# Will this change to a Trainium2 kernel pass its check?

The kernel runs 3 model parts in a row (fastc, vitl, phimoe) on the 8 cores of one Trainium2 chip. It is written with Tile and Bass and kept as a source tree under src/, which a build step joins into one file. The check builds it, runs it in the instruction-level simulator with the race detector on, and compares the outputs with a reference. The source before the change passes.

## The change

~~~diff
--- a/src/common/attention.py
+++ b/src/common/attention.py
@@ -10,10 +10,6 @@
     def play(self, order):
         emit = {"m": self.max, "r": self.minus, "e": self.weigh, "v": self.mix}
         for c in order.replace(" ", ""):
-            if c == "w":
-                self.m.pe.wait(self.pair_free[0])
-                idle_matmul(self.m, self.m.arena.bank(0))
-                continue
             self.warm = c == "M"
             emit[c.lower()](*next(self.left[c.lower()]))
         assert all(next(rest, None) is None for rest in self.left.values())
--- a/src/fastc/plan.py
+++ b/src/fastc/plan.py
@@ -1,5 +1,5 @@
 ROW_TILES = ((0, 1), (2,), (3,), (4, 5), (6,), (7,), (8,), (9,))
 ORDER = (
-    "MMMMM r M" + "e m e r m e m e" + "e m v e v r m e m e" + "e m v e v r e m e" * 4 + "e e v v r w e e" + "e e w v v w e e" + "w v w v"
+    "MMMMM r M" + "e m e r m e m e" + "e m v e v r m e m e" + "e m v e v r e m e" * 4 + "e e v v r e e" + "e e v v e e" + "v v"
 )
 
--- a/src/phimoe/prepare.py
+++ b/src/phimoe/prepare.py
@@ -24,14 +24,14 @@
 def turn_keys(m, h):
     nc, pe, act = m.nc, m.pe, m.act
     with section(m, "ph_keys") as done:
-        for j in range(4):
-            ps = m.arena.bank16(j)
+        for j, b in enumerate((0, 1, 4, 5)):
+            ps = m.arena.bank16(b)
             for n in range(8):
                 t = nc.tensor.transpose(ps[:, n * 128 : n * 128 + 128], h.keys[:, 4 * j + n // 2, n % 2, :], m.const.ident[:, :])
             act.wait(pe.did(t))
             t = act.did(nc.scalar.copy(out=h.keys[:, 4 * j : 4 * j + 4, :, :].rearrange("p b t k -> p (b t k)"), in_=ps))
-            done.at(t, h.keys, m.arena.pairs[j // 2])
-        done.pe = [h.keys, m.const.ident, *m.arena.pairs[0:2]]
+            done.at(t, h.keys, m.arena.pairs[b // 2])
+        done.pe = [h.keys, m.const.ident, m.arena.pairs[0], m.arena.pairs[2]]
 def prepare(m, h):
     with section(m, "ph_prepare") as done:
         Constants(m, h).mask(m, h)
--- a/src/vitl/plan.py
+++ b/src/vitl/plan.py
@@ -1,2 +1,2 @@
-ORDER = "MMM r M" + "e m e r e m e" + "e m v e v r e m e" * 5 + "e e v v w r e w e" + "e e w v v w e w e" + "ww v w v w"
+ORDER = "MMM r M" + "e m e r e m e" + "e m v e v r e m e" * 5 + "e e v v r e e" + "e e v v e e" + "v v"
 
--- a/src/vitl/project.py
+++ b/src/vitl/project.py
@@ -21,7 +21,7 @@
         add_row(m, ps, v.b_o[:, cols], 0, 128)
         y0 = slice(cols.start % 512, (cols.stop - 1) % 512 + 1)
         nc.tensor.matmul(ps, lhsT=m.const.ident[:, :], rhs=v.xr[:, y0], start=False, stop=False)
-    keep_warm(m, 7)
+    keep_warm(m, 2)
     turner.flip(lambda k: v.mix_got[:, k, :], 8)
     mixT = turner.plain(v.mixT[:, :, :], 8)
     for c, (ps, cols) in enumerate(x):
~~~

## Review

The change removes idle matmuls from two attention orders, moves turn_keys from banks 2 and 3 to 4 and 5 for its last two chunks, and shortens keep_warm in vitl. What does the attention player do with pair_free, and who waits there?

~~~text
$ cat -n src/common/attention.py | sed -n '1,80p'
1	from src.common.engines import Banks
2	from src.common.names import ACT, ALU, AXIS_X
3	from src.common.warm import idle_matmul
4	class Attention:
5	    def __init__(self, m, scale, maxes, rows, exps, mixes, rinv, tops):
6	        self.m, self.scale, self.rinv, self.tops, self.read = m, scale, rinv, tops, {}
7	        self.left = {"m": iter(maxes), "r": iter(rows), "e": iter(exps), "v": iter(mixes)}
8	        self.pair_free, self.turn, self.top, self.row, self.exp, self.mixed = [None, None], 0, {}, [], {}, {}
9	        self.ring, self.norm = Banks(m, (4, 5, 6)), None
10	    def play(self, order):
11	        emit = {"m": self.max, "r": self.minus, "e": self.weigh, "v": self.mix}
12	        for c in order.replace(" ", ""):
13	            if c == "w":
14	                self.m.pe.wait(self.pair_free[0])
15	                idle_matmul(self.m, self.m.arena.bank(0))
16	                continue
17	            self.warm = c == "M"
18	            emit[c.lower()](*next(self.left[c.lower()]))
19	        assert all(next(rest, None) is None for rest in self.left.values())
20	    def max(self, q, pieces, width, tile, part, parts):
21	        nc, pe, dve, p = self.m.nc, self.m.pe, self.m.dve, self.turn % 2
22	        self.turn += 1
23	        ps = self.m.arena.pairs[p][:, :, :].rearrange("p b c -> p (b c)")
24	        for _ in range(width // 320 * self.warm):
25	            idle_matmul(self.m, self.m.arena.bank(7))
26	        pe.wait(self.pair_free[p])
27	        for c, keys in pieces:
28	            last = nc.tensor.matmul(ps[:, c : c + keys.shape[1]], lhsT=q, rhs=keys, start=True, stop=True)
29	        dve.wait(pe.did(last))
30	        top = self.tops[:, tile % 4, 64:65]
31	        if part is None:
32	            dve.wait(self.read.get(tile - 4))
33	        t = self.pair_free[p] = dve.did(nc.vector.tensor_reduce(out=top if part is None else part, in_=ps[:, 0:width], axis=AXIS_X, op=ALU.max))
34	        if parts is not None:
35	            dve.wait(t, self.read.get(tile - 4))
36	            t = dve.did(nc.vector.tensor_reduce(out=top, in_=parts, axis=AXIS_X, op=ALU.max))
37	        self.top[tile] = t
38	    def minus(self, tiles, out):
39	        nc, pe, act = self.m.nc, self.m.pe, self.m.act
40	        b = self.ring.take()
41	        ps = self.m.arena.bank(b)[:, 0 : 128 * len(tiles)]
42	        for a, tile in enumerate(tiles):
43	            pe.wait(self.top[tile])
44	            last = nc.tensor.matmul(ps[:, 128 * a : 128 * a + 128], lhsT=self.tops[:, tile % 4, :], rhs=self.m.const.minus[:, :], start=True, stop=True)
45	        t = pe.did(last)
46	        self.read.update(dict.fromkeys(tiles, t))
47	        act.wait(t)
48	        self.row.append(act.did(nc.scalar.copy(out=out, in_=ps[64:65, :])))
49	        self.ring.give(b, self.row[-1])
50	    def weigh(self, window, pieces, width, out, row):
51	        nc, pe, act = self.m.nc, self.m.pe, self.m.act
52	        b = self.ring.take()
53	        ps = self.m.arena.bank(b)
54	        pe.wait(self.row[row])
55	        for c, keys, q in pieces:
56	            last = nc.tensor.matmul(ps[:, c : c + q.shape[1]], lhsT=keys, rhs=q, start=True, stop=True)
57	        act.wait(pe.did(last), self.mixed.get(window - 2))
58	        t = act.did(nc.scalar.activation(out=out, in_=ps[:, 0:width], func=ACT.Exp, scale=self.scale))
59	        self.exp[window] = t
60	        self.ring.give(b, t)
61	    def mix(self, window, column, pieces, end):
62	        nc, pe, dve = self.m.nc, self.m.pe, self.m.dve
63	        ps = self.m.arena.bank(7)
64	        pe.wait(self.exp[window], self.norm)
65	        for k, (weights, values) in enumerate(pieces):
66	            last = nc.tensor.matmul(ps[:, column : column + 65], lhsT=weights, rhs=values, start=k == 0, stop=k == len(pieces) - 1)
67	        t = self.mixed[window] = pe.did(last)
68	        if end:
69	            rows, send, groups = end
70	            got = ps[0:rows, 0 : groups * 65].rearrange("p (s c) -> p s c", c=65)
71	            rinv = self.rinv[0:rows, 0:groups].unsqueeze(2)
72	            dve.wait(t)
73	            dve.wait(dve.did(nc.vector.reciprocal(rinv, got[:, :, 64:65])))
74	            self.norm = dve.did(nc.vector.tensor_tensor(out=send, in0=got[:, :, 0:64], in1=rinv.to_broadcast([rows, groups, 64]), op=ALU.mult))
~~~

The change moves the turn_keys banks from 0 to 3 to banks 0, 1, 4 and 5. What does the rest of src/phimoe/prepare.py place in banks?

~~~text
$ cat -n src/phimoe/prepare.py | sed -n '1,80p'
1	from src.common.engines import section
2	from src.common.names import ALU
3	from src.phimoe.config import OWN
4	class Constants:
5	    def __init__(self, m, h):
6	        nc, dve, pool, c = m.nc, m.dve, m.pool, m.const
7	        g, r = nc.vector, h.cols.n - 2
8	        cos, sin = h.cols.cols[:, r : r + 1], h.cols.cols[:, r + 1 : r + 2]
9	        pool.did(nc.gpsimd.tensor_copy(out=h.ident32[:, :], in_=c.ident[:, :]))
10	        for t, value in ((h.avg, 1 / 1024), (h.root, 1.0)):
11	            pool.did(nc.gpsimd.memset(t[:, :], value))
12	        dve.did(g.memset(h.ones[:, :], 1.0))
13	        for j in range(4):
14	            self.tiles = dve.did(g.tensor_copy(out=h.tiles16[:, j, :], in_=c.ident[0:OWN, 0:OWN]))
15	        dve.wait(h.cols.turn(m, 5))
16	        dve.wait(dve.did(g.tensor_scalar(h.rot[:, :], c.ident[:, :], cos, None, ALU.mult)))
17	        dve.did(g.tensor_scalar(h.rot[0:64, 64:128], c.ident[0:64, 0:64], sin[0:64, :], None, ALU.mult))
18	        dve.did(g.tensor_scalar(h.rot[64:128, 0:64], c.minus[64:128, 64:128], sin[64:128, :], None, ALU.mult))
19	    def mask(self, m, h):
20	        nc, pe, dve, ps = m.nc, m.pe, m.dve, m.arena.bank(4)[0:64, 0:OWN]
21	        pe.wait(self.tiles)
22	        dve.wait(pe.did(nc.tensor.matmul(ps, lhsT=h.tiles16[:, :, :].rearrange("b h c -> b (h c)"), rhs=m.const.ident[0:OWN, 0:OWN], start=True, stop=True)))
23	        dve.did(nc.vector.tensor_scalar(h.mask[:, :], ps, 1.0, 1e30, ALU.subtract, ALU.mult))
24	def turn_keys(m, h):
25	    nc, pe, act = m.nc, m.pe, m.act
26	    with section(m, "ph_keys") as done:
27	        for j in range(4):
28	            ps = m.arena.bank16(j)
29	            for n in range(8):
30	                t = nc.tensor.transpose(ps[:, n * 128 : n * 128 + 128], h.keys[:, 4 * j + n // 2, n % 2, :], m.const.ident[:, :])
31	            act.wait(pe.did(t))
32	            t = act.did(nc.scalar.copy(out=h.keys[:, 4 * j : 4 * j + 4, :, :].rearrange("p b t k -> p (b t k)"), in_=ps))
33	            done.at(t, h.keys, m.arena.pairs[j // 2])
34	        done.pe = [h.keys, m.const.ident, *m.arena.pairs[0:2]]
35	def prepare(m, h):
36	    with section(m, "ph_prepare") as done:
37	        Constants(m, h).mask(m, h)
38	        done.pe = [h.cols.rows, h.tiles16, m.const.ident, m.arena.pairs[2]]
39	        done.dve = [h.ones, h.cols.cols, h.mask, h.rot, h.tiles16, m.const.ident, m.const.minus, m.arena.pairs[2]]
40	        done.pool = [h.ident32, h.avg, h.root, m.const.ident]
~~~

The player handled w by waiting on pair_free[0] and writing bank 0, and after the change a w would reach the emit table without a key. Which orders in src/ exist, and do other ones hold a w?

~~~text
$ grep -rnE 'ORDER|\.play\(|Attention\(|MMM' src
src/vitl/plan.py:1:ORDER = "MMM r M" + "e m e r e m e" + "e m v e v r e m e" * 5 + "e e v v w r e w e" + "e e w v v w e w e" + "ww v w v w"
src/vitl/attend.py:5:from src.vitl.plan import ORDER
src/vitl/attend.py:26:        a = Attention(m, 0.125, *items(m, v), v.rinv, m.const.tops)
src/vitl/attend.py:27:        a.play(ORDER)
src/fastc/plan.py:2:ORDER = (
src/fastc/plan.py:3:    "MMMMM r M" + "e m e r m e m e" + "e m v e v r m e m e" + "e m v e v r e m e" * 4 + "e e v v r w e e" + "e e w v v w e e" + "w v w v"
src/fastc/attend.py:6:from src.fastc.plan import ORDER, ROW_TILES
src/fastc/attend.py:37:        a = Attention(m, 0.125, *items(m, f), f.rinv, m.const.tops)
src/fastc/attend.py:38:        a.play(ORDER)
~~~

Orders in src/ exist for vitl and fastc, and both lose each w while keeping m, r, e and v in the same sequence, so no w reaches emit. prepare.py showed turn_keys filling done.at and done.pe lists inside section. How does section turn these lists into orders, and what do Banks, did and wait do?

~~~text
$ cat -n src/common/engines.py | sed -n '1,80p'
1	from contextlib import contextmanager
2	class Line:
3	    def __init__(self, sem, engine):
4	        self.engine, self.sem, self.n, self.seen = engine, sem, 0, {}
5	    def did(self, ins):
6	        ins.then_inc(self.sem, 1)
7	        self.n += 1
8	        return self, self.n
9	    def wait(self, *ticks):
10	        for tick in ticks:
11	            if tick is None:
12	                continue
13	            line, n = tick
14	            if self.seen.get(line, 0) < n:
15	                self.engine.wait_ge(line.sem, n)
16	                self.seen[line] = n
17	    def now(self):
18	        return self, self.n
19	class Done:
20	    def __init__(self):
21	        self.pe, self.act, self.dve, self.pool, self.more = [], [], [], [], {}
22	    def at(self, tick, *tensors):
23	        line, n = tick
24	        self.more.setdefault((line.sem, n), []).extend(tensors)
25	@contextmanager
26	def section(m, name):
27	    lines = {"pe": m.pe, "act": m.act, "dve": m.dve, "pool": m.pool}
28	    for line in lines.values():
29	        line.n, line.seen = 0, {}
30	    done, table = Done(), {}
31	    with m.tc.tile_critical(name=name, done=table):
32	        yield done
33	        for key, line in lines.items():
34	            tensors = getattr(done, key)
35	            assert line.n > 0 or not tensors, (name, key)
36	            if line.n:
37	                table.setdefault((line.sem, line.n), []).extend(whole(t) for t in tensors)
38	        for key, tensors in done.more.items():
39	            table.setdefault(key, []).extend(whole(t) for t in tensors)
40	def whole(t):
41	    return t[(slice(None),) * len(t.shape)]
42	class Banks:
43	    def __init__(self, m, banks):
44	        self.m, self.banks, self.turn, self.free = m, banks, 0, {}
45	    def take(self):
46	        b = self.banks[self.turn % len(self.banks)]
47	        self.turn += 1
48	        self.m.pe.wait(self.free.get(b))
49	        return b
50	    def give(self, b, tick):
51	        self.free[b] = tick
~~~

The diff shortens keep_warm in src/vitl/project.py from 7 to 2, and attention.py imports idle_matmul from src/common/warm.py. Does keep_warm produce any count that another engine waits on?

~~~text
$ cat -n src/common/warm.py | sed -n '1,20p'
1	def idle_matmul(m, out):
2	    pick = m.const.pick[:, :, :].rearrange("p j c -> p (j c)")
3	    return m.nc.tensor.matmul(out, lhsT=m.const.ident[:, :], rhs=pick[:, 0:512], start=True, stop=True)
4	def stay_warm(m, n, free=None, bank=0):
5	    m.pe.wait(free)
6	    keep_warm(m, n - 1, bank)
7	    m.pe.did(idle_matmul(m, m.arena.bank(bank)))
8	def keep_warm(m, n, bank=0):
9	    for _ in range(n):
10	        idle_matmul(m, m.arena.bank(bank))
~~~

Where is turn_keys called?

~~~text
$ grep -rnE 'turn_keys|prepare\(|attend\(|project\(|turn_bias|to_owners|last_to_all|leave\(|tile_critical' src
src/vitl/project.py:8:def turn_bias(m, v):
src/vitl/project.py:33:def project(m, v, h):
src/vitl/project.py:55:def last_to_all(m, h, cc):
src/vitl/attend.py:24:def attend(m, v):
src/vitl/attend.py:35:def to_owners(v):
src/schedule.py:14:from src.phimoe.prepare import prepare, turn_keys
src/schedule.py:23:from src.vitl.project import last_to_all, project, turn_bias
src/schedule.py:36:        fc_attend.attend(m, f)
src/schedule.py:37:        cc.send(fc_attend.to_owners(f))
src/schedule.py:48:        turn_keys(m, h)
src/schedule.py:52:    turn_bias(m, v)
src/schedule.py:59:        vl_attend.attend(m, v)
src/schedule.py:60:        cc.send(vl_attend.to_owners(v))
src/schedule.py:62:    prepare(m, h)
src/schedule.py:66:        project(m, v, h)
src/schedule.py:67:        last_to_all(m, h, cc)
src/schedule.py:81:        ph_attend.attend(m, h, own)
src/schedule.py:88:        leave(m, h, own)
src/common/engines.py:31:    with m.tc.tile_critical(name=name, done=table):
src/phimoe/leave.py:4:def leave(m, h, own):
src/phimoe/prepare.py:24:def turn_keys(m, h):
src/phimoe/prepare.py:35:def prepare(m, h):
src/phimoe/attend.py:59:def attend(m, h, own):
src/fastc/conv.py:7:def project(m, f, done, key, w, hT, order, bank):
src/fastc/conv.py:64:        xn = project(m, f, done, "b_o", f.wo, turned_mix, in_turn(4), 4)
src/fastc/conv.py:91:        project(m, f, done, "b_pw2", f.pw2, turned_dw, range(4), 0)
src/fastc/attend.py:27:def attend(m, f):
src/fastc/attend.py:45:def to_owners(f):
src/fastc/qkv.py:15:        def project(g, i, hT):
src/fastc/qkv.py:43:        project(0, 0, hT0)
src/fastc/qkv.py:45:        project(0, 1, hT0)
src/fastc/qkv.py:48:            project(1, i, hT1)
~~~

In which order does schedule.py trace the sections around turn_keys?

~~~text
$ cat -n src/schedule.py | sed -n '1,80p'
1	from src.common.exchange import aside, in_written_order, on_core_0, opened
2	from src.common.names import BF16, SP
3	from src.common.stream import Stream
4	from src.fastc import attend as fc_attend
5	from src.fastc.conv import conv
6	from src.fastc.config import EPS
7	from src.fastc.ffn import ffn, then_norm
8	from src.fastc.final import second_group, then_out, to_next, to_rows, turn_out
9	from src.fastc.qkv import queries_keys, to_heads, values, values_to_heads
10	from src.fastc.start import Meanwhile, load_small, start
11	from src.fastc.state import Fastc
12	from src.phimoe import attend as ph_attend
13	from src.phimoe.leave import leave, mix_to_all, y2_of_all
14	from src.phimoe.prepare import prepare, turn_keys
15	from src.phimoe.rows import shares_to_all
16	from src.phimoe.state import Phimoe
17	from src.vitl import attend as vl_attend
18	from src.vitl.config import PIECES
19	from src.vitl.enter import enter
20	from src.vitl.fold import Fold, fold_bias_now
21	from src.vitl.last import last_mlp
22	from src.vitl.mlp import Own, rest
23	from src.vitl.project import last_to_all, project, turn_bias
24	from src.vitl.state import Vitl
25	def fastc(m, f, v, h, stream):
26	    start(m, f, stream)
27	    ffn(m, f, f.xin, "f1", f.f1up, f.f1down, Meanwhile(m, f), then_norm(m, f, EPS), 3)
28	    with opened(m, [f.qT[0:64, :], f.kT[0:64, :]], 2) as cc:
29	        queries_keys(m, f)
30	        cc.send(*to_heads(f))
31	    with opened(m, [f.V[:, :, 0:64]], 3, "values") as cc:
32	        values(m, f)
33	        cc.send(*values_to_heads(f))
34	    stream.start(4, 5, 6, 7, behind=(f.kT, f.V))
35	    with opened(m, [f.mix_got[0:84, :, :]], 1) as cc:
36	        fc_attend.attend(m, f)
37	        cc.send(fc_attend.to_owners(f))
38	    load_small(m, f, v, h)
39	    stream.start(8, 9, behind=(f.mix_got,))
40	    with opened(m, [c[:, :, :, :] for c in v.c_all], 2) as cc:
41	        conv(m, f)
42	        stream.start(10, 11)
43	        ffn(m, f, f.x, "f2", f.f2up, f.f2down, Fold(m, v), then_out(m, f), 5, now=(0,))
44	        turn_out(m, f, 0)
45	        cc.send(to_next(f, v, 0))
46	        second_group(m, f)
47	        fold_bias_now(m, v)
48	        turn_keys(m, h)
49	        turn_out(m, f, 1)
50	        cc.send(to_next(f, v, 1))
51	def vitl(m, f, v, h, stream, y0_all):
52	    turn_bias(m, v)
53	    enter(m, v)
54	    stream.start(12, behind=v.c_all)
55	    aside(m, (), *to_rows(f, y0_all))
56	    stream.start(13, 14)
57	    v.load_late(m, y0_all)
58	    with opened(m, [v.mix_got[:, :, :]], 1) as cc:
59	        vl_attend.attend(m, v)
60	        cc.send(vl_attend.to_owners(v))
61	    m.nc.sync.dma_start(out=m.outs[0][:, :], in_=y0_all[:, :])
62	    prepare(m, h)
63	    stream.start(16, behind=(v.mix_got,))
64	    own = Own(m, v)
65	    with opened(m, [h.last_got[:, :, :]], 1, "last") as cc:
66	        project(m, v, h)
67	        last_to_all(m, h, cc)
68	    with opened(m, [h.shares[:, :, :]], 1) as cc:
69	        last_mlp(m, v, h, own)
70	        cc.send(shares_to_all(h))
71	    stream.start(17, 15, 18, behind=(h.shares,))
72	    return own
73	def phimoe(m, v, h, own):
74	    store = m.nc.sync.dma_start
75	    rows = m.outs[1][:, :].rearrange("(r p) f -> p r f", p=128)
76	    def y1_out(i):
77	        cols = slice(PIECES[i][0], PIECES[i][0] + PIECES[i][1])
78	        store(out=rows[:, 0, cols], in_=v.y1[i][:, :])
79	        store(out=rows[:, 1:8, cols], in_=h.y1_all[i][:, 1:8, :])
80	    with opened(m, [h.mix_all[:, :, :]], 1) as cc:
~~~

The earlier grep named src/fastc/attend.py as a player of the fastc order. What do its done lists claim for pairs and pick once the w matmuls are gone?

~~~text
$ cat -n src/fastc/attend.py | sed -n '1,55p'
1	from src.common.attention import Attention
2	from src.common.engines import section
3	from src.common.exchange import swap
4	from src.common.warm import keep_warm, stay_warm
5	from src.fastc.config import GROUPS, HALO, OWN, ROWS, WINDOW
6	from src.fastc.plan import ORDER, ROW_TILES
7	def items(m, f):
8	    maxes, exps, mixes = [], [], []
9	    for i in range(10):
10	        q = f.qT[:, HALO + 128 * i : HALO + 128 * i + 128]
11	        for c in range(2):
12	            keys = [(0, f.kT[:, 640 * c : 640 * c + 512]), (512, f.kT[:, 640 * c + 512 : 640 * c + 640])]
13	            maxes.append((q, keys, 640, i, f.part[:, i, c : c + 1], f.part[:, i, :] if c else None))
14	    rows = [(ts, f.qT[64:65, HALO + 128 * ts[0] : HALO + 128 * ts[-1] + 128]) for ts in ROW_TILES]
15	    tiles = [f.kT[:, OWN * r : OWN * r + 128] for r in range(8)] + [f.rest[:, j, :] for j in range(2)]
16	    for r in range(8):
17	        PT, q = f.PT[r % 2], f.qT[:, OWN * r : OWN * r + WINDOW]
18	        for first in (0, 3, 6, 9):
19	            ks = range(first, min(first + 3, 10))
20	            n = len(ks) * WINDOW
21	            exps.append((r, [(WINDOW * a, tiles[k], q) for a, k in enumerate(ks)], n, PT[:, WINDOW * first : WINDOW * first + n], r))
22	        for g in range(GROUPS):
23	            at = [WINDOW * k + ROWS * g for k in range(10)]
24	            pieces = [(PT[:, c : c + 128], f.V[:, k, 0:65]) for k, c in enumerate(at)]
25	            mixes.append((r, 65 * g, pieces, (ROWS, f.mix_send[:, r, :, :], GROUPS) if g else None))
26	    return maxes, rows, exps, mixes
27	def attend(m, f):
28	    nc, pool = m.nc, m.pool
29	    with section(m, "fc_attend") as done:
30	        by_core = f.kT[:, :].rearrange("p (r t) -> p r t", t=OWN)
31	        for j in range(2):
32	            rest = pool.did(nc.gpsimd.tensor_copy(out=f.rest[:, j, :].rearrange("p (r t) -> p r t", t=16), in_=by_core[:, :, 128 + 16 * j : 144 + 16 * j]))
33	        for PT in f.PT:
34	            zero = pool.did(nc.gpsimd.memset(PT[:, 10 * WINDOW :], 0.0))
35	        keep_warm(m, 13)
36	        m.pe.wait(rest, zero)
37	        a = Attention(m, 0.125, *items(m, f), f.rinv, m.const.tops)
38	        a.play(ORDER)
39	        stay_warm(m, 12, a.pair_free[0])
40	        m.act.did(nc.scalar.activation(out=f.rinv[:, 3:4], in_=m.const.half[0:ROWS, 0:1], func=m.fn.Silu))
41	        done.pe = [f.qT, f.kT, f.rest, f.V, m.const.tops, m.const.minus, m.const.ident, m.const.pick, *f.PT, *m.arena.pairs]
42	        done.act = [f.qT, f.rinv, m.const.half, *f.PT, *m.arena.pairs[2:]]
43	        done.dve = [f.part, m.const.tops, f.rinv, f.mix_send, m.arena.pairs[0], m.arena.pairs[1], m.arena.pairs[3]]
44	        done.pool = [f.kT, f.rest, *f.PT]
45	def to_owners(f):
46	    return swap(f.mix_got[0:ROWS, :, :].rearrange("p g (r c) -> p g r c", c=64), f.mix_send[:, :, :, :], "R p S g c -> S p g R c")
~~~

schedule.py traces second_group before turn_keys and turn_out on both sides of it. What pair 2 accesses and lists do turn_out and second_group hold?

~~~text
$ cat -n src/fastc/final.py | sed -n '1,80p'
1	from src.common.engines import section
2	from src.common.exchange import to_all
3	from src.common.names import ALU
4	from src.common.warm import keep_warm
5	from src.fastc.config import EPS, HALO, ROWS
6	from src.fastc.ffn import join
7	from src.vitl.config import EPS as NEXT_EPS
8	def then_out(m, f):
9	    nc, dve = m.nc, m.dve
10	    def tail(done, g, tick):
11	        f.norm.part(m, g, 0, f.x[:, g, :], tick)
12	        dve.wait(f.norm.measure(m, g, EPS))
13	        mean, root = f.norm.rows_of(g)
14	        dve.wait(dve.did(nc.vector.scalar_tensor_tensor(f.x[:, g, :], f.x[:, g, :], mean, f.bc["g_out"][:, :], ALU.subtract, ALU.mult)))
15	        made = dve.did(nc.vector.scalar_tensor_tensor(f.y0[g][:, :], f.x[:, g, :], root, f.bc["b_out"][:, :], ALU.mult, ALU.add))
16	        done.at(f.norm.norm(m, g, f.y0[g][:, :], NEXT_EPS, made), f.norm.xn[g], f.y0[g], *f.bc.values())
17	    return tail
18	def turn_out(m, f, g):
19	    with section(m, "turn_out") as done:
20	        keep_warm(m, 4 if g else 1)
21	        ps = m.arena.bank16(6 + g)[:, 0:512].rearrange("p (k t) -> p k t", t=128)
22	        for k in range(4):
23	            t = m.nc.tensor.transpose(ps[:, k, :], f.norm.xn[g][:, k:512:4], m.const.ident[:, :])
24	        m.act.wait(m.pe.did(t))
25	        own = slice(HALO, ROWS) if g == 0 else slice(0, ROWS - HALO)
26	        m.act.did(m.nc.scalar.copy(out=f.cT[g][:, :, :], in_=ps[:, :, own]))
27	        done.pe = [f.norm.xn[g], m.const.ident, m.const.pick, m.arena.pairs[0], m.arena.pairs[3]]
28	        done.act = [f.cT[g], m.arena.pairs[3]]
29	def second_group(m, f):
30	    with section(m, "second_group") as done:
31	        join(m, f, done, f.x, 1, None, then_out(m, f))
32	        done.dve = [f.x, *f.norm.own()]
33	        done.pool = [f.norm.rstd, f.norm.mv, m.const.half]
34	def to_next(f, v, g):
35	    return to_all(v.c_all[g][:, :, :, :].rearrange("p r k t -> p r (k t)"), f.cT[g][:, :, :].rearrange("p k t -> p (k t)"), "R p f -> S p R f")
36	def to_rows(f, y0_all):
37	    rows = y0_all[:, :].rearrange("(r g p) f -> g r p f", g=2, p=80)
38	    return to_all(rows[0], f.y0[0][HALO:ROWS, :], "R p f -> S R p f"), to_all(rows[1], f.y0[1][0:80, :], "R p f -> S R p f")
~~~

schedule.py traces ffn f2 with Fold before turn_keys. Which banks does ffn write, which engines read them, and do its lists cover the last read?

~~~text
$ cat -n src/fastc/ffn.py | sed -n '1,80p'
1	from src.common.consts import add_row
2	from src.common.engines import Banks, section
3	from src.common.names import ACT, ALU
4	from src.common.norms import Turner, in_turn
5	from src.common.warm import keep_warm
6	from src.fastc.config import GROUPS, HIDDEN, ROWS
7	def add_bias(m, out, rows, r, n):
8	    return m.nc.tensor.matmul(out, lhsT=rows[:, :], rhs=m.const.ident[:, r : r + 1].to_broadcast([128, n]), start=False, stop=True)
9	def up_tiles(m, f, up, tag, hT, banks):
10	    nc, pe, act, ticks = m.nc, m.pe, m.act, []
11	    for t in range(16):
12	        b, w, c = banks.take(), up[t * len(up) // 16], (t // 4 * 512 + t % 4) % (HIDDEN // len(up))
13	        ps = m.arena.bank(b)[:, 0 : GROUPS * ROWS].rearrange("p (g t) -> p g t", g=GROUPS)
14	        for i, k in enumerate(in_turn(4)):
15	            pe.wait(hT[0][k], hT[1][k])
16	            last = nc.tensor.matmul(ps, lhsT=w[:, k, c : c + 509 : 4], rhs=f.hT[:, :, k, :], start=i == 0, stop=i == 3)
17	        act.wait(pe.did(last))
18	        ticks.append(act.did(nc.scalar.activation(out=f.hid[:, :, t, :], in_=ps, func=ACT.Silu, bias=f.b_up(tag, t))))
19	        banks.give(b, ticks[t])
20	    return ticks
21	def ffn(m, f, x, tag, up, down, meanwhile, tail, warm, now=(0, 1)):
22	    nc, pe, act, s = m.nc, m.pe, m.act, f.norm
23	    rows, columns = 16 // len(down), f.early if tag == "f1" else f.late
24	    row, at = f.row("b_" + tag + "down")
25	    with section(m, "ffn_" + tag) as done:
26	        turner, hT = Turner(m, done, f.hT, ROWS), []
27	        for g in range(GROUPS):
28	            turner.flip(lambda k: s.xn[g][:, 128 * k : 128 * k + 128], 4)
29	            done.at(pe.now(), s.xn[g])
30	            if g == 0:
31	                meanwhile.before()
32	            keep_warm(m, 3 if g else warm, 3)
33	            hT.append(turner.scaled(f.hT[:, g, :, :], 4, lambda k: f.cols("g_" + tag, k), lambda k: f.cols("b_" + tag, k), alone=g == 0))
34	        meanwhile.emit()
35	        hid = up_tiles(m, f, up, tag, hT, Banks(m, (0, 1, 2, 3)))
36	        meanwhile.later(hid[1])
37	        done.at(pe.now(), f.hT, m.arena.pairs[0], m.arena.pairs[1])
38	        done.at(act.now(), m.arena.pairs[0], m.arena.pairs[1])
39	        for g in range(GROUPS):
40	            ps = m.arena.bank(4 + g)[0:ROWS, :]
41	            add_row(m, ps, row, at, ROWS)
42	            for k in range(16):
43	                pe.wait(hid[k])
44	                last = nc.tensor.matmul(ps, lhsT=f.hid[:, g, k, :], rhs=down[k // rows][:, k % rows, :], start=False, stop=k == 15)
45	            made = pe.did(last)
46	            if g in now:
47	                join(m, f, done, x, g, made, tail)
48	            if g == 0:
49	                meanwhile.between()
50	        meanwhile.end()
51	        done.pe += [*up, *down, f.rows, m.const.ident, m.const.pick, f.hid, m.arena.pairs[2]]
52	        done.act += [columns.cols, f.hid, f.b_ups]
53	        done.dve += [f.x, *s.own(), columns.cols]
54	        done.pool += [s.rstd, s.mv, m.const.half]
55	        meanwhile.last(done)
56	def join(m, f, done, x, g, made, tail):
57	    m.dve.wait(made)
58	    old, home = (x[g][:, :], x[g]) if isinstance(x, list) else (x[:, g, :], x)
59	    t = m.dve.did(m.nc.vector.scalar_tensor_tensor(f.x[:, g, :], m.arena.bank(4 + g)[0:ROWS, :], 0.5, old, ALU.mult, ALU.add))
60	    done.at(t, m.arena.pairs[2], home)
61	    tail(done, g, t)
62	def then_norm(m, f, eps):
63	    def tail(done, g, tick):
64	        done.at(f.norm.norm(m, g, f.x[:, g, :], eps, tick), f.norm.xn[g])
65	    return tail
~~~

schedule.py traces fold_bias_now directly before turn_keys, and the old turn_keys shared pair 1 with banks 2 and 3 there. What does the fold do, and what does it list?

~~~text
$ cat -n src/vitl/fold.py | sed -n '1,60p'
1	from src.common.engines import section
2	from src.common.names import ALU
3	class Fold:
4	    def __init__(self, m, v):
5	        self.m, self.v = m, v
6	    def before(self):
7	        pass
8	    def emit(self):
9	        m, v, nc, dve = self.m, self.v, self.m.nc, self.m.dve
10	        t = dve.did(nc.vector.tensor_copy(out=v.gain[:, :], in_=v.gb16[:, 0, :]))
11	        three = lambda t: t.rearrange("p (j c) -> p j c", j=3)
12	        for k in range(4):
13	            dve.wait(t)
14	            dve.wait(dve.did(nc.vector.tensor_scalar(three(v.low[:, :]), v.raw[:, k:24:8, :], v.gain[:, k : k + 1], None, ALU.mult)))
15	            t = dve.did(nc.vector.scalar_tensor_tensor(three(v.folded[:, k, :]), v.raw[:, 4 + k : 24 : 8, :], v.gain[:, 4 + k : 5 + k], three(v.low[:, :]), ALU.mult, ALU.add))
16	    def later(self, tick):
17	        v, nc, dve = self.v, self.m.nc, self.m.dve
18	        zero = [dve.did(nc.vector.memset(t, 0.0)) for t in (v.bv2[:, :], v.b_o[:, :], v.qT[:, :, :], v.kT[:, :, :])][-1]
19	        dve.wait(zero)
20	        dve.did(nc.vector.memset(v.kT[64:65, :, :], 1.0))
21	        dve.did(nc.vector.memset(v.V[:, :, :, 64:65], 1.0))
22	    def between(self):
23	        pass
24	    def end(self):
25	        self.v.cols.turn(self.m, 0, line=self.m.act)
26	    def last(self, done):
27	        v = self.v
28	        done.pe += [v.cols.rows]
29	        done.act += [v.cols.cols, self.m.arena.pairs[0]]
30	        done.dve += [v.low, v.raw, v.folded, v.gain, v.gb16, v.qT, v.kT, v.V, v.bv2, v.b_o]
31	def fold_bias_now(m, v):
32	    with section(m, "fold_bias") as done:
33	        fold_bias(m, v)
34	        done.pe = [v.raw, v.gb16, v.bv, m.const.pick, m.arena.pairs[1]]
35	        done.dve = [v.bias, v.bv2, v.cols.cols, m.arena.pairs[1]]
36	def fold_bias(m, v):
37	    nc, pe, dve, c = m.nc, m.pe, m.dve, v.cols
38	    ps = m.arena.bank(2)
39	    for j in range(2):
40	        for k in range(8):
41	            t = nc.tensor.matmul(ps[:, j : j + 1], lhsT=v.raw[:, 8 * j + k, :], rhs=v.gb16[:, 1, k : k + 1], start=k == 0, stop=k == 7)
42	    dve.wait(pe.did(t))
43	    a = c.at["b_q"]
44	    dve.did(nc.vector.tensor_tensor(v.bias[:, :], ps[:, 0:2], c.cols[:, a : a + 2], ALU.add))
45	    ps = m.arena.bank(3)[0:1, 0:128]
46	    for k in range(8):
47	        nc.tensor.matmul(ps, lhsT=v.gb16[:, 1, k : k + 1], rhs=v.raw[:, 16 + k, :], start=k == 0, stop=False)
48	    dve.wait(pe.did(nc.tensor.matmul(ps, lhsT=m.const.pick[0:1, 0, 0:1], rhs=v.bv[:, :], start=False, stop=True)))
49	    dve.did(nc.vector.tensor_copy(out=v.bv2[0:1, :], in_=ps))
~~~

Those lines showed second_group's DVE read of bank 5 listed with pair 2 in join, and fold_bias on pair 1. enter comes after the turn_keys phase. Which engine touches banks 4 and 5 first, and what does it list for pair 2?

~~~text
$ cat -n src/vitl/enter.py | sed -n '1,70p'
1	from src.common.consts import add_row
2	from src.common.engines import section
3	from src.common.names import ACT, ALU
4	from src.common.warm import keep_warm
5	MANY = 480
6	def in_order(t, part):
7	    return t[:, 64:1024].rearrange("p (r g t) -> p r g t", g=2, t=80)[:, :, part, :]
8	def collect(m, v, part):
9	    pool, g = m.pool, m.nc.gpsimd
10	    for k in range(4):
11	        t = pool.did(g.tensor_copy(out=v.c[:, k, MANY * part : MANY * part + MANY].rearrange("p (r t) -> p r t", t=80), in_=v.c_all[part][:, 2:8, k, :]))
12	    if part:
13	        t = pool.did(g.tensor_copy(out=v.c[:, :, 2 * MANY : 1024], in_=v.c_all[1][:, 1, :, 16:80]))
14	    return t
15	def queries_keys(m, v, part):
16	    nc, pe, act, dve = m.nc, m.pe, m.act, m.dve
17	    def emit(ps, first, cores, skip, to_q, to_k):
18	        for j, (line, out, to) in enumerate(((dve, v.qT, to_q), (act, v.kT, to_k))):
19	            rhs = v.c_all[part][:, first : first + cores, :, skip:80]
20	            for k in range(4):
21	                t = nc.tensor.matmul(ps[j], lhsT=v.folded[:, k, 128 * j : 128 * j + 128], rhs=rhs[:, :, k, :], start=k == 0, stop=k == 3)
22	            line.wait(pe.did(t))
23	            for h in range(2):
24	                p = slice(64 * h, 64 * h + 64)
25	                src, dst = ps[j][p, :].rearrange("p (r t) -> p r t", r=cores), to(out[0:64, h, :])
26	                if j:
27	                    act.did(nc.scalar.activation(out=dst, in_=src, func=ACT.Identity, bias=v.bias[p, j : j + 1]))
28	                else:
29	                    dve.did(nc.vector.tensor_scalar(dst, src, v.bias[p, j : j + 1], None, ALU.add))
30	    as_comes = lambda first, n, cores: lambda t: t[:, first : first + n].rearrange("p (r t) -> p r t", r=cores)
31	    emit([m.arena.bank(part)[:, 0:MANY], m.arena.bank(2 + part)[:, 0:MANY]], 2, 6, 0, lambda t: in_order(t, part), as_comes(MANY * part, MANY, 6))
32	    if part:
33	        emit([m.arena.bank(4)[:, 0:64], m.arena.bank(5)[:, 0:64]], 1, 1, 16, as_comes(0, 64, 1), as_comes(2 * MANY, 64, 1))
34	def values(m, v, ready, plan):
35	    nc, pe = m.nc, m.pe
36	    pe.wait(ready)
37	    for tiles, b, line in plan:
38	        for n, t in enumerate(tiles):
39	            ps = m.arena.bank(b)[:, 128 * n : 128 * n + 128]
40	            add_row(m, ps, v.bv2[:, :], 0, 128)
41	            for k in range(4):
42	                last = nc.tensor.matmul(ps, lhsT=v.c[:, k, 128 * t : 128 * t + 128], rhs=v.folded[:, k, 256:384], start=False, stop=k == 3)
43	        line.wait(pe.did(last))
44	        src = m.arena.bank(b)[:, 0 : 128 * len(tiles)].rearrange("p (a c) -> p a c", c=64)
45	        out = v.V[:, tiles[0] : tiles[-1] + 1, :, :].rearrange("p t h c -> p (t h) c")[:, :, 0:64]
46	        line.did(nc.scalar.copy(out=out, in_=src) if line is m.act else nc.vector.tensor_copy(out=out, in_=src))
47	def enter(m, v):
48	    nc, pe, act, dve = m.nc, m.pe, m.act, m.dve
49	    with section(m, "vl_enter_0") as done:
50	        act.did(nc.scalar.activation(out=v.rinv[:, 0:1], in_=m.const.half[:, 0:1], func=ACT.Exp))
51	        keep_warm(m, 3)
52	        ready = collect(m, v, 0)
53	        queries_keys(m, v, 0)
54	        values(m, v, ready, (((0, 1), 4, dve), ((2,), 6, act)))
55	        done.pe = [v.c_all[0], v.c, v.folded, v.bv2, m.const.ident, m.const.pick, *m.arena.pairs]
56	        done.act = [v.rinv, m.const.half, v.kT, v.V, v.bias, m.arena.pairs[1], m.arena.pairs[3]]
57	        done.dve = [v.qT, v.V, v.bias, m.arena.pairs[0], m.arena.pairs[2]]
58	        done.pool = [v.c_all[0], v.c]
59	    with section(m, "vl_enter_1") as done:
60	        ready = collect(m, v, 1)
61	        queries_keys(m, v, 1)
62	        values(m, v, ready, (((3, 4), 6, dve), ((5, 6), 7, act), ((7,), 0, dve)))
63	        done.pe = [v.c_all[1], v.c, v.folded, v.bv2, m.const.pick, *m.arena.pairs]
64	        done.act = [v.kT, v.V, v.bias, *m.arena.pairs[1:]]
65	        done.dve = [v.qT, v.V, v.bias, m.arena.pairs[0], *m.arena.pairs[2:]]
66	        done.pool = [v.c_all[1], v.c]
~~~

PE and ACT freedom around turn_keys was not shown by these lines and is weighed as likely harmless.

## Verdict

1. The change drops the w idle matmuls from both attention orders, moves turn_keys from banks 2 and 3 to 4 and 5 for its last two chunks, and shortens one keep_warm.
2. Orders: without w, the sequence of m, r, e and v is the same. The dropped wait on pair_free[0] guarded the idle write to bank 0. Max waits for pair_free itself (attention.py 26), minus for top (43), weigh for ring and row (52, 54), mix for exp and norm (64). The fastc stay_warm still waits for pair_free[0]. The M matmuls still read pick, so the fastc lists stay true.
3. Project: idle matmuls write bank 0 and count nothing (warm.py 8 to 10).
4. The heaviest risk is bank 5: ffn f2 leaves group 1 there and second_group reads it on DVE. second_group is traced before turn_keys (schedule.py 46, 48), and join lists pair 2 at its DVE tick (ffn.py 60), so Tile makes the transposes wait.
5. After turn_keys, pair 2 is listed for PE and for the ACT copies, so enter's bank 4 write waits. fold_bias lists pair 1 for PE and DVE, so enter's later pair 1 writes wait too.
6. Cycle: the join needs ffn's PE result, listed earlier, and nothing from turn_keys. Reordering of PE and ACT by Tile was not read to the end; it stays open, likely harmless.

Forecast: passes.

## The check

~~~text
tile_stack_fastc_vitl_phimoe.py: 39 modules, 1926 lines
Relative error of output 0 in the simulator: 3.701e-03
Relative error of output 1 in the simulator: 4.550e-03
Relative error of output 2 in the simulator: 5.666e-03
1 passed
~~~

## What the pass rests on

The changed kernel passed, with relative errors of 3.701e-03, 4.550e-03 and 5.666e-03 on outputs 0 to 2. This run is to find out whether safety rests on the tick under which second_group lists pair 2, because turn_keys now writes bank 5. Does the race detector object once that tick lies ahead of the read?

The vector read of bank 5 in join, run from second_group, is listed with pair 2 at its own tick (src/fastc/ffn.py line 60). From that entry Tile makes the transposes of turn_keys into bank 5 wait for the read. The patch lists pair 2 at an earlier vector tick, that of a memset of statistics which are rewritten later. PE then likely waits for the memset alone, and the last transposes into bank 5 are unordered with the read, so the detector should report a race.

~~~diff
--- a/src/fastc/final.py
+++ b/src/fastc/final.py
@@ -28,7 +28,10 @@
         done.act = [f.cT[g], m.arena.pairs[3]]
 def second_group(m, f):
     with section(m, "second_group") as done:
+        early = m.dve.did(m.nc.vector.memset(f.norm.stats[:, 1, :, :], 0.0))
         join(m, f, done, f.x, 1, None, then_out(m, f))
+        done.more = {k: [t for t in ts if t is not m.arena.pairs[2]] for k, ts in done.more.items()}
+        done.at(early, m.arena.pairs[2])
         done.dve = [f.x, *f.norm.own()]
         done.pool = [f.norm.rstd, f.norm.mv, m.const.half]
 def to_next(f, v, g):
~~~

The build should succeed and the simulator should stop with a RaceCondition on banks45 between a PE transpose of ph_keys and the vector scalar_tensor_tensor of second_group that reads bank 5.

~~~text
tile_stack_fastc_vitl_phimoe.py: 39 modules, 1929 lines
E   concourse.bass_interp.WorkerRaceCondition: Worker process crashed during simulation: 1 (exit code 1), 2 (exit code 1), 3 (exit code 1), 4 (exit code 1), 5 (exit code 1), 6 (exit code 1), 7 (exit code 1), 8 (exit code 1)
E   Worker 1 raised bass_rust.PsumBankConflict: PSUM bank conflict (core 0): PE WRITE(banks45) and the earlier DVE READ(banks45) both use PSUM bank 5, partitions 0-31, and nothing orders them: the earlier instruction is DVE instruction #199 and engine PE is only synchronized with DVE instructions through #198. Two engines may not access one 2048-byte PSUM bank within the same 32-partition quadrant at the same time, reads included and whether or not their bytes overlap (here partitions 0-83 on DVE and 0-127 on PE): the bank is one single-ported RAM per partition and the hardware does not arbitrate. On trn2 the NEFF runs to completion and NRT reports TRAINIUM_NC_ERROR_TYPE_PSUM_COLLISION (NRT_EXEC_COMPLETED_WITH_ERR, code 1004), a colliding read can return corrupted data and a colliding Activation or DVE write is mostly dropped; measured for every pairing of a PE write, an Activation read or write and a DVE read or write in one block, clean across quadrants and across banks. Order the two with a semaphore wait, or put them on different banks. (neuron-cc's scheduler fences such pairs, i
E   Prior Instruction I-2181 : DVE TensorScalarPtr wait:S[did_pe]>=169 out=[dt.float32@timed_kernel/fc_x_112_set+512:[[1024, 84], [1, 512]]] in=[dt.float32@banks45_set+512:[[1024, 84], [1, 512]], 0.5, dt.float32@timed_kernel/fc_x_112_set+512:[[1024, 84], [1, 512]]] op0=AluOpType.mult reverse0=False op1=AluOpType.add reverse1=False apply_transpose=False is_tensor_scalar_addr=False is_scalar_tensor_tensor=True is_tensor_tensor_scan=False negate_second_output=False  update:S[did_dve]++1 layer=timed_kernel
E   Current Instruction I-2273 :  PE Matmult out=[dt.bfloat16@banks45_set+1024:[[2048, 128], [1, 128]]] in=[dt.bfloat16@timed_kernel/ident_94_set:[[128, 128], [1, 128]], dt.bfloat16@timed_kernel/ph_keys_224_set+3072:[[4096, 128], [1, 128]]] start_tensor_calc=True stop_tensor_calc=True is_transpose=True tile_size=(128, 128) tile_position=(0, 0)  layer=timed_kernel
E   Prior READ AP: PhysicalAccessPattern(ap=[[1024, 84], [1, 512]], offset=512, dtype=dt.float32, dynamic_ap_info=None, memref='banks45', memsetref='banks45_set', shape_register=None, bass_ap=None)
E   Current WRITE AP: PhysicalAccessPattern(ap=[[2048, 128], [1, 128]], offset=1024, dtype=dt.bfloat16, dynamic_ap_info=None, memref='banks45', memsetref='banks45_set', shape_register=None, bass_ap=None)
E   Prior Instruction Traceback:
E     File "test_sim_stack_fastc_vitl_phimoe.py", line 1161, in test_tile_stack_fastc_vitl_phimoe
E       _rtest()
E     File "test_sim_stack_fastc_vitl_phimoe.py", line 867, in test_tile_stack_fastc_vitl_phimoe
E       _ret = tile_stack_fastc_vitl_phimoe_kernel(tc, ins, outs)
E     File "src/main.py:12, in tile_stack_fastc_vitl_phimoe_kernel
E       schedule__run(common_machine__Machine(tc, ins, outs))
E     File "src/schedule.py:103, in schedule__run
E       schedule__fastc(m, f, v, h, stream)
E     File "src/schedule.py:46, in schedule__fastc
E       fastc_final__second_group(m, f)
E     File "src/fastc/final.py:32, in fastc_final__second_group
E       fastc_ffn__join(m, f, done, f.x, 1, None, fastc_final__then_out(m, f))
E     File "src/fastc/ffn.py:59, in fastc_ffn__join
E       t = m.dve.did(m.nc.vector.scalar_tensor_tensor(f.x[:, g, :], m.arena.bank(4 + g)[0:fastc_config__ROWS, :], 0.5, old, common_names__ALU.mult, common_names__ALU.add))
E   Current Instruction Traceback:
E     File "test_sim_stack_fastc_vitl_phimoe.py", line 1161, in test_tile_stack_fastc_vitl_phimoe
E       _rtest()
E     File "test_sim_stack_fastc_vitl_phimoe.py", line 867, in test_tile_stack_fastc_vitl_phimoe
E       _ret = tile_stack_fastc_vitl_phimoe_kernel(tc, ins, outs)
E     File "src/main.py:12, in tile_stack_fastc_vitl_phimoe_kernel
E       schedule__run(common_machine__Machine(tc, ins, outs))
E     File "src/schedule.py:103, in schedule__run
E       schedule__fastc(m, f, v, h, stream)
E     File "src/schedule.py:48, in schedule__fastc
E       phimoe_prepare__turn_keys(m, h)
E     File "src/phimoe/prepare.py:30, in phimoe_prepare__turn_keys
E       t = nc.tensor.transpose(ps[:, n * 128 : n * 128 + 128], h.keys[:, 4 * j + n // 2, n % 2, :], m.const.ident[:, :])
E   (The other workers' errors are in this exception's `raised`, and on stderr.)
1 failed
~~~

## Why

In src/fastc/ffn.py, join reads bank 5 on DVE for second_group and lists pair 2 (banks45) at that read's own did_dve tick. schedule.py traces turn_keys after second_group, and its last chunk now transposes into bank 5. With pair 2 listed at the tick of an added memset instead, PE was synchronized only through DVE instruction #198, the read was #199, and the run failed with PsumBankConflict on bank 5. No run isolates the removed w matmuls or the shorter keep_warm.

The source before the change and the changed version both list pair 2 at the tick of join's read and passed, while the run that listed it at an earlier tick, with turn_keys in bank 5, failed.

Read before the verdict: src/common/attention.py:1-80, src/phimoe/prepare.py:1-80, src/common/engines.py:1-80, src/common/warm.py:1-20, src/schedule.py:1-80, src/fastc/attend.py:1-55, src/fastc/final.py:1-80, src/fastc/ffn.py:1-80, src/vitl/fold.py:1-60, src/vitl/enter.py:1-70.
